# Will this change to a Trainium2 kernel pass its check?

The kernel runs 3 model parts in a row (pythia1b, helium, granmoe) on the 8 cores of one Trainium2 chip. It is written with Tile and Bass and kept as a source tree under src/, which a build step joins into one file. The check builds it, runs it in the instruction-level simulator with the race detector on, and compares the outputs with a reference. The source before the change passes.

## The change

~~~diff
--- a/src/granmoe/body.py
+++ b/src/granmoe/body.py
@@ -7,15 +7,14 @@
 from src.pythia1b import finish as p_finish
 from src.pythia1b import second
 FILL = 2
-def decode(k, lane_1, meanwhile):
+def decode(k, lane_1):
     k.act.preload_act_table_set("natural_log_exp_and_others")
     late, lane_0 = second.down_late(k, (0, 1, 2, 3)), h_finish.fold_on_dve(k, 0)
     values = prepare.sort_values(k)
     squared = project.inputs(k, 6)
     take(lane_1)
     h_body.send_lane(k, 1)
-    meanwhile(k)
-    project.root(k, 7, squared)
+    project.root(k, 4, squared)
     projected = project.products(k, 5)
     take(late, FILL)
     project.keep(k, 5, projected)
@@ -27,13 +26,13 @@
     take(values)
     take(lane_0)
     folded = h_finish.fold(k, 1, 0)
-    attend.sums(k, (6, 7), powers)
+    attend.sums(k, (6, 5), powers)
     halves = [(slice(96 * n, 96 * n + 96), k.a[f"rows_h{n}"][:, :OWN]) for n in range(2)]
     k.pieces_h = to_rows(k, k.a["own_h"], halves, 2, ("act", "dve"), folded, k.folded_h)
-    mixed = attend.mix(k, 5)
+    mixed = attend.mix(k, 1)
     k.part_z = attend.output(k, 4, mixed)
     finish.residual(k, 6)
 def late_rows(k):
-    p_finish.open_late(k, (5, 7))
-    k.pieces_late = p_finish.rows_late(k, (5, 7))
+    p_finish.open_late(k, (5, 0))
+    k.pieces_late = p_finish.rows_late(k, (5, 0))
 
--- a/src/helium/body.py
+++ b/src/helium/body.py
@@ -1,10 +1,12 @@
 from src.common import exchange
 from src.common.exchange import arrival, sent
 from src.common.fold import to_rows
-from src.common.shapes import EARLY
+from src.common.shapes import EARLY, OWN
 from src.helium import down, gate_up, norm
 from src.pythia1b import finish
 DOWN_BANKS = (0, 1, 2, 3)
+EARLY_BANK = 7
+LAST_BANK = 7
 def squares(k, lane):
     norm.squares(k, lane, sent(k, "part_b0"), sent(k, "part_b1"))
 def inputs(k):
@@ -15,7 +17,9 @@
 def gate_and_up(k):
     k.joined, k.gated = [None] * 7, [None] * 7
     k.act.preload_act_table_set("natural_log_exp_and_others")
+    opened = finish.residual(k, "early", EARLY_BANK)
     filled = gate_up.together(k, (0, 1, 2))
+    folded_early = finish.fold_early(k, EARLY_BANK, opened)
     norm.root(k, 1)
     k.act.preload_act_table_set("silu_and_others")
     gate_up.scale(k, 0, filled)
@@ -23,19 +27,21 @@
     for f in range(4):
         gate_up.join(k, f)
         gate_up.scale(k, f + 2, filled if f == 0 else gate_up.single(k, f + 2))
+        if f == 1:
+            early_rows(k, folded_early)
     gate_up.join(k, 4)
     gate_up.join(k, 5)
     gate_up.scale(k, 6, gate_up.single(k, 6))
     gate_up.join(k, 6)
     k.gate_up_done = k.now("pe")
+def early_rows(k, folded):
+    (k.piece_early,) = to_rows(k, k.a["own_early"], [(slice(0, EARLY), k.a["rows_early"][:, :OWN])], EARLY_BANK, ("act",), folded)
 def down_first(k):
     for d in range(3):
         down.product(k, d, DOWN_BANKS[d], range(6))
-    opened = finish.residual(k, "early", 4)
     for d in range(8):
-        bank = DOWN_BANKS[d % 4]
+        bank = LAST_BANK if d == 7 else DOWN_BANKS[d % 4]
         down.keep_part(k, d, bank, down.product(k, d, bank, range(6, 7) if d < 3 else range(7)), "act")
-    k.folded_early = finish.fold_early(k, 4, opened)
 def down_lane(k, lane):
     for n, d in enumerate(range(8 + lane, 16, 2)):
         bank = DOWN_BANKS[n % 4]
@@ -44,6 +50,4 @@
 def send_lane(k, lane):
     send = exchange.lane_of(k.a["send_h"], lane)
     exchange.scatter(k, f"part_h{lane}", send, k.a[f"recv_h{lane}"], k.now("act"), k.now("dve"), arrival(k, "gated"))
-def early_rows(k):
-    (k.piece_early,) = to_rows(k, k.a["own_early"], [(slice(0, EARLY), k.a["piece_early"])], 5, ("act",), k.folded_early)
 
--- a/src/pythia1b/plan.py
+++ b/src/pythia1b/plan.py
@@ -29,16 +29,15 @@
     ("recv_y0", "act", 6144, (P, 8, HALF), BF16, "down_b", "gate_up"),
     ("recv_y1", "act", 9216, (P, 8, HALF), BF16, "down_b", "gate_up"),
     ("send_early", "w1", 56832, (P, TILES, EARLY), BF16, "down_b", "hdown"),
-    ("recv_early", "act", 16896, (P, 8, 2 * EARLY), BF16, "down_b", "hdown"),
+    ("recv_early", "act", 16896, (P, 8, 2 * EARLY), BF16, "down_b", "gate_up"),
     ("send_late", "w1", 26624, (P, TILES, LATE), BF16, "hdown", "decode"),
     ("recv_late", "w1", 42496, (P, 8, 2 * LATE), BF16, "hdown", "decode"),
     ("own_b", "const", 4096, (P, 2, HALF), BF16, "down_b", "decode"),
-    ("own_early", "const", 4864, (P, 2, EARLY), BF16, "hdown", "decode"),
+    ("own_early", "const", 4864, (P, 2, EARLY), BF16, "gate_up", "gate_up"),
     ("fold_tmp", "act", 12288, (P, 2, 2 * EARLY), F32, "down_b", "decode"),
     ("piece_b", "act", 67712, (96, 2, OWN), BF16, "down_a", "hdown"),
-    ("piece_early", "w1", 37376, (P, OWN), BF16, "hdown", "decode"),
     ("rows_b", "act", 36864, (96, 2, 2048), BF16, "down_a", "gate_up"),
-    ("rows_early", "w1", 28672, (P, 2048), BF16, "hdown", "final"),
+    ("rows_early", "act", 45056, (P, 2048), BF16, "gate_up", "gate_up"),
     ("rows_late", "w1", 32768, (LATE, 2048), BF16, "hdown", "final"),
     ("gains", "const", 0, (P, 88), F32, "front", "final"),
     ("rows_8", "const", 4096, (9, 1024), BF16, "front", "front"),
--- a/src/schedule.py
+++ b/src/schedule.py
@@ -20,18 +20,18 @@
         layer_two(k)
         finish_first(k, section)
         store.rows_landed(k, section, "rows_b")
+        store.rows_landed(k, section, "rows_early")
     store.prompt_b(k)
+    store.prompt_early(k)
     with k.open("second") as section:
         forget_first(k)
         end_of_layer_two(k)
         layer_three(k)
-        store.rows_landed(k, section, "rows_early")
         section.finish("rows_h0", k.pieces_h[0])
         section.finish("rows_h1", k.pieces_h[1])
         section.finish("g_part recv_z", k.part_z)
         section.finish("g_rows", k.residual_kept)
         section.finish("rows_late", *k.pieces_late)
-    store.prompt_early(k)
     stored(k, "rows_h0", store.helium_0)
     stored(k, "rows_h1", store.helium_1)
     stored(k, "rows_late", store.prompt_late)
@@ -51,7 +51,6 @@
     section.finish("hid_a", k.hid_ready[0, 7])
     section.finish("mix_t", k.mixed)
     section.finish("own_b", k.folded_b)
-    section.finish("own_early", k.folded_early)
     section.finish("f_q f_k f_v", k.weights_folded)
     section.finish("keys_t", k.keys_repeated)
     section.finish("recv_y0 recv_y1", k.h_in_ready[1, 7])
@@ -64,7 +63,7 @@
     section.finish_loads("g_wo")
 def forget_first(k):
     k.hid_ready, k.joined = {key: None for key in k.hid_ready}, [None] * 7
-    k.mixed = k.folded_early = k.keys_repeated = k.cleared = k.kept = None
+    k.mixed = k.keys_repeated = k.cleared = k.kept = None
 def stored(k, rows, out):
     with k.open(rows) as section:
         store.rows_landed(k, section, rows)
@@ -103,6 +102,7 @@
     h_body.inputs(k)
     exchange.signal(k, "read", k.kept, *k.squared, k.h_in_ready[1, 7])
     h_body.gate_and_up(k)
+    exchange.to_root(k, [from_first_columns(k, "rows_early", k.piece_early, arrival(k, "y1"))])
     exchange.signal(k, "gated", k.gate_up_done)
     prepare.clear_parts(k)
     h_body.down_first(k)
@@ -111,14 +111,10 @@
     k.stream.feed(g_load.past(k, "v_past", "v_stage"))
     take(h_body.down_lane(k, 0))
     h_body.send_lane(k, 0)
-    h_body.early_rows(k)
-def early_rows_to_root(k):
-    early = exchange.Job("rows_early", [row_transfer(k.a["piece_early"], k.a["rows_early"])], (k.piece_early, arrival(k, "gated")))
-    exchange.to_root(k, [early])
 def layer_three(k):
     lane_1 = h_body.down_lane(k, 1)
     take(lane_1, 2)
-    g_body.decode(k, lane_1, early_rows_to_root)
+    g_body.decode(k, lane_1)
     second.send_late(k, k.late_parts, arrival(k, "gated"))
     g_body.late_rows(k)
     z = exchange.Job("z", [(lambda rank: k.a["recv_z"][:, rank, :], k.a["g_part"])], (k.part_z,), from_root=False)
~~~

## Review

The diff calls from_first_columns and exchange.to_root in src/schedule.py with rows_early, piece_early and the arrival y1. Where are from_first_columns, row_transfer, to_root, rows_landed, and every use of rows_early, own_early and recv_early in src?

~~~text
$ grep -rnE 'from_first_columns|row_transfer|to_root|rows_landed|_early|rows_early|prompt_early' src
src/schedule.py:2:from src.common.exchange import arrival, row_transfer, sent
src/schedule.py:22:        store.rows_landed(k, section, "rows_b")
src/schedule.py:28:        store.rows_landed(k, section, "rows_early")
src/schedule.py:34:    store.prompt_early(k)
src/schedule.py:54:    section.finish("own_early", k.folded_early)
src/schedule.py:67:    k.mixed = k.folded_early = k.keys_repeated = k.cleared = k.kept = None
src/schedule.py:70:        store.rows_landed(k, section, rows)
src/schedule.py:92:    second.down_early(k, range(0, 16, 2))
src/schedule.py:94:    halves = [row_transfer(k.a["piece_b"][:, n, :], k.a["rows_b"][:, n]) for n in range(2)]
src/schedule.py:95:    exchange.to_root(k, [exchange.Job("rows_b", halves, (*k.pieces_b, arrival(k, "y1")))])
src/schedule.py:96:    second.send_early(k)
src/schedule.py:115:def early_rows_to_root(k):
src/schedule.py:116:    early = exchange.Job("rows_early", [row_transfer(k.a["piece_early"], k.a["rows_early"])], (k.piece_early, arrival(k, "gated")))
src/schedule.py:117:    exchange.to_root(k, [early])
src/schedule.py:121:    g_body.decode(k, lane_1, early_rows_to_root)
src/schedule.py:125:    rows = [from_first_columns(k, f"rows_h{n}", k.pieces_h[n]) for n in range(2)]
src/schedule.py:126:    exchange.to_root(k, [*rows, z, from_first_columns(k, "rows_late", *k.pieces_late)])
src/schedule.py:127:def from_first_columns(k, rows, *ready):
src/schedule.py:128:    return exchange.Job(rows, [row_transfer(k.a[rows][:, :OWN], k.a[rows])], ready, from_root=False)
src/common/exchange.py:24:def to_root(k, jobs):
src/common/exchange.py:68:def row_transfer(piece, rows):
src/common/store.py:4:def rows_landed(k, section, rows, *more):
src/common/store.py:12:def prompt_early(k):
src/common/store.py:13:    _rows(k, k.outs[0][:EARLY, :], k.a["rows_early"])
src/pythia1b/plan.py:31:    ("send_early", "w1", 56832, (P, TILES, EARLY), BF16, "down_b", "hdown"),
src/pythia1b/plan.py:32:    ("recv_early", "act", 16896, (P, 8, 2 * EARLY), BF16, "down_b", "hdown"),
src/pythia1b/plan.py:36:    ("own_early", "const", 4864, (P, 2, EARLY), BF16, "hdown", "decode"),
src/pythia1b/plan.py:39:    ("piece_early", "w1", 37376, (P, OWN), BF16, "hdown", "decode"),
src/pythia1b/plan.py:41:    ("rows_early", "w1", 28672, (P, 2048), BF16, "hdown", "final"),
src/pythia1b/finish.py:32:def fold_early(k, bank, opened):
src/pythia1b/finish.py:33:    k.hold(k.dve, arrival(k, "part_early"))
src/pythia1b/finish.py:34:    take(sum_parts(k, k.a["recv_early"]))
src/pythia1b/second.py:39:def down_early(k, tiles):
src/pythia1b/second.py:41:        mlp.down_tiles(k, [d, d + 1], 0, EARLY_TOKENS, (5, 6, 7, 4)[d // 2 % 4], k.a["send_early"][:, d : d + 2, :])
src/pythia1b/second.py:42:def send_early(k):
src/pythia1b/second.py:43:    exchange.scatter(k, "part_early", both_lanes(k.a["send_early"]), k.a["recv_early"], k.now("act"), arrival(k, "y1"))
src/helium/body.py:38:    k.folded_early = finish.fold_early(k, 4, opened)
src/helium/body.py:48:    (k.piece_early,) = to_rows(k, k.a["own_early"], [(slice(0, EARLY), k.a["piece_early"])], 5, ("act",), k.folded_early)
~~~

The grep showed from_first_columns at src/schedule.py:127-128 building a job with from_root=False, while the old early job at line 116 left the default; to_root and row_transfer lie in src/common/exchange.py:24 and 68. What does from_root change in the transfers, semaphores and counts there?

~~~text
$ cat -n src/common/exchange.py | sed -n '1,80p'
1	from typing import NamedTuple
2	from concourse.libnrt import PhysicalAddress
3	from concourse.replica_groups import get_dma_mask_from_physical, logical_to_physical_core_id
4	from src.common.order import Mark
5	from src.common.shapes import CORES, OWN
6	NODE_CORES, ALL_ENGINES = 128, 16
7	class Port:
8	    def __init__(self, k, name):
9	        self.arrived, self.sent = (k.tc.alloc_semaphore(f"{kind}_{name}") for kind in ("arrived", "sent"))
10	        self.total, self.own = 0, k.pool.remote_dma_broadcast_local_sem_inc
11	def _open(k, name, after):
12	    port = k.ports[name] = Port(k, name)
13	    k.hold(k.pool, *after)
14	    return port
15	def _send(k, name, out, in_, after, **pattern):
16	    port = _open(k, name, after)
17	    inst = k.pool.remote_dma_broadcast_einops(out, in_, port.arrived, port.sent, **pattern)
18	    port.total = inst.ins.remote_sem_inc()
19	class Job(NamedTuple):
20	    name: str
21	    transfers: list
22	    after: tuple
23	    from_root: bool = True
24	def to_root(k, jobs):
25	    ports = [Port(k, job.name) for job in jobs]
26	    for port, job in zip(ports, jobs):
27	        senders = range(0 if job.from_root else 1, CORES)
28	        port.total, port.own = sum(_engines(r) for r in senders) * len(job.transfers), ALL_ENGINES * len(job.transfers)
29	        k.ports[job.name] = port
30	    for arm in k.pool.switch_core_id(n=NODE_CORES):
31	        rank = arm.logical % CORES
32	        root = PhysicalAddress.from_phys(logical_to_physical_core_id(arm.logical - rank))
33	        mask = get_dma_mask_from_physical(arm.pa.phys, root.phys)
34	        assert mask.bit_count() == _engines(rank)
35	        for port, job in zip(ports, jobs):
36	            for mark in job.after:
37	                k.pool.wait_ge(mark.sem, mark.value)
38	            sent = 0
39	            if rank or job.from_root:
40	                for to, source in job.transfers:
41	                    k.pool.remote_dma(to(rank), source, port.arrived, port.sent, root.pnc, root.rid, mask)
42	                    sent += _engines(rank)
43	            if rank:
44	                k.pool.sem_inc(port.arrived, port.total)
45	            if sent < port.own:
46	                k.pool.sem_inc(port.sent, port.own - sent)
47	def all_sent(k):
48	    for name in k.ports:
49	        k.hold(k.pool, sent(k, name))
50	def _engines(rank):
51	    return ALL_ENGINES if rank < CORES // 2 else 8
52	def arrival(k, name):
53	    return Mark(k.ports[name].arrived, k.ports[name].total, None)
54	def sent(k, name):
55	    return Mark(k.ports[name].sent, k.ports[name].own, None)
56	def signal(k, name, *after):
57	    port = _open(k, name, after)
58	    inst = k.pool.remote_sem_update_broadcast(port.arrived, port.sent)
59	    port.total = inst.ins.remote_sem_inc()
60	def scatter(k, name, send, recv, *after):
61	    _send(k, name, recv, send, after, rearrange="R p S t -> S p R t")
62	def lane_of(ap, lane):
63	    return ap.rearrange("p (i j) t -> p j i t", j=2)[:, lane]
64	def both_lanes(ap):
65	    return ap.rearrange("p (i j) t -> p i (j t)", j=2)
66	def gather(k, name, mine, every, *after):
67	    _send(k, name, every, mine, after, repeat="R p f -> S p R f")
68	def row_transfer(piece, rows):
69	    return lambda rank: rows[:, rank * OWN : (rank + 1) * OWN], piece
~~~

Lines 24-46 show that from_root=False skips the send of rank 0, still waits every mark of job.after, and pads sent; the sender waits only local marks. What do the section ends in src/schedule.py finish?

~~~text
$ cat -n src/schedule.py | sed -n '1,80p'
1	from src.common import consts, exchange, store, vectors
2	from src.common.exchange import arrival, row_transfer, sent
3	from src.common.kit import take
4	from src.common.shapes import OWN
5	from src.granmoe import body as g_body
6	from src.granmoe import finish as g_finish
7	from src.granmoe import load as g_load
8	from src.granmoe import prepare
9	from src.granmoe import project
10	from src.helium import body as h_body
11	from src.helium import load as h_load
12	from src.pythia1b import load, norm, prompt, second
13	def run(k):
14	    with k.open("constants", ends=("pool",)):
15	        consts.emit(k)
16	        norm.constants(k)
17	        prepare.constants(k)
18	    with k.open("first") as section:
19	        layer_one(k)
20	        layer_two(k)
21	        finish_first(k, section)
22	        store.rows_landed(k, section, "rows_b")
23	    store.prompt_b(k)
24	    with k.open("second") as section:
25	        forget_first(k)
26	        end_of_layer_two(k)
27	        layer_three(k)
28	        store.rows_landed(k, section, "rows_early")
29	        section.finish("rows_h0", k.pieces_h[0])
30	        section.finish("rows_h1", k.pieces_h[1])
31	        section.finish("g_part recv_z", k.part_z)
32	        section.finish("g_rows", k.residual_kept)
33	        section.finish("rows_late", *k.pieces_late)
34	    store.prompt_early(k)
35	    stored(k, "rows_h0", store.helium_0)
36	    stored(k, "rows_h1", store.helium_1)
37	    stored(k, "rows_late", store.prompt_late)
38	    with k.open("final"):
39	        g_finish.fold(k, 1)
40	        exchange.all_sent(k)
41	    store.decoded(k)
42	def finish_first(k, section):
43	    section.finish("hid_b", k.keys_read)
44	    section.finish("h_hid h_root", k.joined[6])
45	    section.finish("h_down w_o w_down", k.now("pe"))
46	    for bank in k.banks[:4]:
47	        section.finish(f"bank{bank.number}", *bank.free)
48	    section.finish("x w_v w_q w_k h_a h_m w_up", k.up_done)
49	    section.finish("w_gate h_up_lo h_up_hi h_in0 h_in1 recv_b0 recv_b1", k.gate_up_done)
50	    section.finish("k_past", k.keys_read)
51	    section.finish("hid_a", k.hid_ready[0, 7])
52	    section.finish("mix_t", k.mixed)
53	    section.finish("own_b", k.folded_b)
54	    section.finish("own_early", k.folded_early)
55	    section.finish("f_q f_k f_v", k.weights_folded)
56	    section.finish("keys_t", k.keys_repeated)
57	    section.finish("recv_y0 recv_y1", k.h_in_ready[1, 7])
58	    section.finish("y_last", k.kept)
59	    section.finish("send_h recv_x", k.now("act"))
60	    section.finish("recv_z", k.parts_cleared)
61	    section.finish("g_x g_mix", k.cleared)
62	    section.finish("x_own", k.small["rest"].now())
63	    section.finish("rows_2", k.small["biases"].now())
64	    section.finish_loads("g_wo")
65	def forget_first(k):
66	    k.hid_ready, k.joined = {key: None for key in k.hid_ready}, [None] * 7
67	    k.mixed = k.folded_early = k.keys_repeated = k.cleared = k.kept = None
68	def stored(k, rows, out):
69	    with k.open(rows) as section:
70	        store.rows_landed(k, section, rows)
71	    out(k)
72	def layer_one(k):
73	    for sp_half, act_half in zip(load.prompt(k, 0), load.prompt(k, 1)):
74	        k.stream.load(k.sp, *sp_half)
75	        k.stream.load(k.act, *act_half)
76	    vectors.load_gains(k)
77	    vectors.load_small(k)
78	    k.stream.feed(load.projections(k) + load.up(k) + load.out(k))
79	    vectors.load_own(k)
80	    k.stream.feed(g_load.projections(k) + g_load.past(k, "k_past", "k_past"))
~~~

Lines 24-46 of src/common/exchange.py show that each sender waits on marks of its own core before writing the root's memory, so rows_early at act 45056 depends on who lived there. src/pythia1b/plan.py sets the placement. Which tiles share those bytes, and until which phase?

~~~text
$ cat -n src/pythia1b/plan.py | sed -n '1,70p'
1	from src.common.arena import BF16, F32
2	from src.common.shapes import EARLY, HALF, LATE, OWN, P, T, TILES
3	BUFFERS = [
4	    ("x", "w1", 0, (P, 3, 2048), BF16, "front", "front"),
5	    ("w_v", "w1", 12288, (P, 2, 2048), BF16, "front", "qk"),
6	    ("w_q", "w1", 20480, (P, 2, 2048), BF16, "front", "qk"),
7	    ("w_k", "w1", 28672, (P, 2, 2048), BF16, "front", "qk"),
8	    ("h_a", "w1", 36864, (P, TILES, T), BF16, "front", "qk"),
9	    ("h_m", "w1", 49280, (P, TILES, T), BF16, "front", "up"),
10	    ("w_up", "w2", 0, (P, 2, 8192), BF16, "front", "up"),
11	    ("w_o", "w3", 0, (P, 2, 2048), BF16, "front", "decode"),
12	    ("w_down", "w3", 8192, (P, 8, 2048), BF16, "front", "decode"),
13	    ("hid_b", "act", 0, (P, 8, HALF), BF16, "attend", "down_b"),
14	    ("hid_a", "act", 3072, (P, 8, HALF), BF16, "up", "decode"),
15	    ("q_t", "act", 6144, (P, 2, T), BF16, "qk", "attend"),
16	    ("k_t", "act", 7680, (P, 2, T), BF16, "qk", "attend"),
17	    ("trig_raw", "act", 9216, (32, 2, T // 32, 32), BF16, "front", "qk"),
18	    ("junk", "act", 12288, (P, 2048), BF16, "front", "front"),
19	    ("v_r", "act", 13824, (P, 3, OWN), BF16, "qk", "attend"),
20	    ("probs", "act", 11520, (P, 3, T), BF16, "attend", "attend"),
21	    ("probs_t", "act", 9216, (P, 3, T), BF16, "attend", "attend"),
22	    ("mix_t", "act", 15360, (P, 2, T), BF16, "attend", "decode"),
23	    ("rope_tab", "act", 16896, (64, 2, T), BF16, "front", "attend"),
24	    ("rope_tmp", "act", 18432, (64, 2, T), F32, "attend", "attend"),
25	    ("x_own", "act", 66176, (P, 3, OWN), BF16, "front", "decode"),
26	    ("send_b", "act", 21504, (P, TILES, HALF), BF16, "down_b", "down_a"),
27	    ("recv_b0", "act", 27648, (P, 8, HALF), BF16, "front", "down_a"),
28	    ("recv_b1", "act", 30720, (P, 8, HALF), BF16, "front", "down_a"),
29	    ("recv_y0", "act", 6144, (P, 8, HALF), BF16, "down_b", "gate_up"),
30	    ("recv_y1", "act", 9216, (P, 8, HALF), BF16, "down_b", "gate_up"),
31	    ("send_early", "w1", 56832, (P, TILES, EARLY), BF16, "down_b", "hdown"),
32	    ("recv_early", "act", 16896, (P, 8, 2 * EARLY), BF16, "down_b", "hdown"),
33	    ("send_late", "w1", 26624, (P, TILES, LATE), BF16, "hdown", "decode"),
34	    ("recv_late", "w1", 42496, (P, 8, 2 * LATE), BF16, "hdown", "decode"),
35	    ("own_b", "const", 4096, (P, 2, HALF), BF16, "down_b", "decode"),
36	    ("own_early", "const", 4864, (P, 2, EARLY), BF16, "hdown", "decode"),
37	    ("fold_tmp", "act", 12288, (P, 2, 2 * EARLY), F32, "down_b", "decode"),
38	    ("piece_b", "act", 67712, (96, 2, OWN), BF16, "down_a", "hdown"),
39	    ("piece_early", "w1", 37376, (P, OWN), BF16, "hdown", "decode"),
40	    ("rows_b", "act", 36864, (96, 2, 2048), BF16, "down_a", "gate_up"),
41	    ("rows_early", "w1", 28672, (P, 2048), BF16, "hdown", "final"),
42	    ("rows_late", "w1", 32768, (LATE, 2048), BF16, "hdown", "final"),
43	    ("gains", "const", 0, (P, 88), F32, "front", "final"),
44	    ("rows_8", "const", 4096, (9, 1024), BF16, "front", "front"),
45	    ("rows_1", "const", 352, (4, P), BF16, "front", "front"),
46	    ("rows_2", "act", 68736, (15, OWN), BF16, "front", "decode"),
47	    ("pick_biases", "act", 69248, (3, P), BF16, "front", "decode"),
48	    ("bias", "const", 928, (P, 20), F32, "front", "final"),
49	    ("stats", "const", 1024, (P, 3, 24), F32, "front", "front"),
50	    ("moments", "const", 1312, (P, 3, 2), F32, "front", "front"),
51	    ("norm_scale", "const", 1344, (P, 3), F32, "front", "front"),
52	    ("act_sums", "const", 1376, (P, 4), F32, "front", "front"),
53	    ("row_max", "const", 1408, (P, 3, 2), F32, "front", "down_a"),
54	    ("row_sum", "const", 1440, (P, 3, 2), F32, "front", "down_a"),
55	]
56	GAIN_A, BIAS_A, GAIN_M, BIAS_M, GAIN_H, GAIN_G = 0, 16, 32, 48, 64, 80
57	B_Q, B_K, B_V, B_O, B_DOWN, B_UP, B_OUT = 0, 2, 4, 6, 8, 10, 18
~~~

src/pythia1b/plan.py:41 and the diff show rows_early moving from w1 28672 to act 45056, living only in gate_up; lines 13-39 there list no other start near 45056, and src/schedule.py:54 still finishes own_early before the change. Which tiles of the other plans cover act from 13000 to 49999 or const 4096 onward, and where is the phase order?

~~~text
$ grep -rnE '"act", (1[3-9]|[234][0-9])[0-9]{3},|"const", [45][0-9]{3}|PHASES|STAGES|"hdown", "mix"|"front", "(qk|start)", "attend"' src
src/common/arena.py:6:PHASES = ("front", "qk", "attend", "up", "down_b", "down_a", "gate_up", "hdown", "decode", "final")
src/common/arena.py:15:        self.span = range(PHASES.index(first), PHASES.index(last) + 1)
src/pythia1b/plan.py:19:    ("v_r", "act", 13824, (P, 3, OWN), BF16, "qk", "attend"),
src/pythia1b/plan.py:22:    ("mix_t", "act", 15360, (P, 2, T), BF16, "attend", "decode"),
src/pythia1b/plan.py:23:    ("rope_tab", "act", 16896, (64, 2, T), BF16, "front", "attend"),
src/pythia1b/plan.py:24:    ("rope_tmp", "act", 18432, (64, 2, T), F32, "attend", "attend"),
src/pythia1b/plan.py:26:    ("send_b", "act", 21504, (P, TILES, HALF), BF16, "down_b", "down_a"),
src/pythia1b/plan.py:27:    ("recv_b0", "act", 27648, (P, 8, HALF), BF16, "front", "down_a"),
src/pythia1b/plan.py:28:    ("recv_b1", "act", 30720, (P, 8, HALF), BF16, "front", "down_a"),
src/pythia1b/plan.py:32:    ("recv_early", "act", 16896, (P, 8, 2 * EARLY), BF16, "down_b", "hdown"),
src/pythia1b/plan.py:35:    ("own_b", "const", 4096, (P, 2, HALF), BF16, "down_b", "decode"),
src/pythia1b/plan.py:36:    ("own_early", "const", 4864, (P, 2, EARLY), BF16, "hdown", "decode"),
src/pythia1b/plan.py:40:    ("rows_b", "act", 36864, (96, 2, 2048), BF16, "down_a", "gate_up"),
src/pythia1b/plan.py:44:    ("rows_8", "const", 4096, (9, 1024), BF16, "front", "front"),
src/granmoe/plan.py:6:    ("k_past", "act", 36864, (ROWS, SEQS, LANES * HEAD), BF16, "front", "down_b"),
src/granmoe/plan.py:7:    ("v_stage", "act", 36864, (ROWS, SEQS, LANES * HEAD), BF16, "hdown", "decode"),
src/granmoe/plan.py:9:    ("g_wq", "act", 49152, (P, TILES, 2 * HEAD), BF16, "front", "up"),
src/granmoe/plan.py:14:    ("keys_t", "act", 49152, (P, PAIRS, COLUMNS), BF16, "down_b", "decode"),
src/helium/plan.py:9:    ("h_sq", "act", 21504, (P, 2, 8, HALF), BF16, "gate_up", "gate_up"),
src/helium/plan.py:10:    ("h_in0", "act", 27648, (P, 8, HALF), BF16, "gate_up", "gate_up"),
src/helium/plan.py:11:    ("h_in1", "act", 30720, (P, 8, HALF), BF16, "gate_up", "gate_up"),
src/helium/plan.py:13:    ("h_root", "act", 14336, (P, HALF), F32, "gate_up", "gate_up"),
src/helium/plan.py:14:    ("h_tmp0", "act", 33792, (P, 2, HALF), F32, "gate_up", "gate_up"),
src/helium/plan.py:15:    ("h_tmp1", "act", 35328, (P, 2, HALF), F32, "gate_up", "gate_up"),
src/helium/plan.py:16:    ("send_h", "act", 21504, (P, TILES, HALF), BF16, "hdown", "decode"),
src/helium/plan.py:17:    ("send_x", "const", 5632, (P, 192), BF16, "hdown", "decode"),
src/helium/plan.py:18:    ("recv_h0", "act", 27648, (P, 8, HALF), BF16, "hdown", "decode"),
src/helium/plan.py:19:    ("recv_h1", "act", 30720, (P, 8, HALF), BF16, "hdown", "decode"),
src/helium/plan.py:22:    ("own_h", "act", 14336, (P, 2, HALF), BF16, "decode", "decode"),
~~~

The grep gave the phase order at src/common/arena.py:6 and, at src/granmoe/plan.py:6-7, k_past and v_stage both starting at act 36864; v_stage begins in hdown, right after rows_early's gate_up. The widths need SEQS, LANES and HEAD. What are those values, and where are rows_landed, _rows, open, finish and feed defined?

~~~text
$ grep -rnE '^[A-Z, _0-9]*\b(SEQS|LANES|HEAD|EARLY|OWN)\b[A-Z, _0-9]* = |def (rows_landed|_rows|open|finish|finish_loads|hold|now|feed|load|sum_parts|to_rows|residual|together|single|keep_part|prompt_b|past|keys_read)\b|keys_read =|class ' src
src/common/kit.py:7:class Kit:
src/common/kit.py:20:    def open(self, name, ends=("pe", "act", "dve")):
src/common/kit.py:22:    def hold(self, engine, *marks):
src/common/kit.py:30:    def now(self, engine):
src/common/arena.py:10:class Buffer:
src/common/arena.py:20:class Arena:
src/common/stream.py:3:class Stream:
src/common/stream.py:7:    def load(self, queue, name, out, in_, *after):
src/common/stream.py:16:    def feed(self, loads, *after):
src/common/order.py:3:class Mark(NamedTuple):
src/common/order.py:7:class Count:
src/common/order.py:14:    def now(self):
src/common/order.py:16:class Bank:
src/common/order.py:19:class Past(dict):
src/common/order.py:22:class Section:
src/common/order.py:25:    def finish(self, names, *marks):
src/common/order.py:28:    def finish_loads(self, names):
src/common/order.py:69:def hold(k, engine, marks):
src/common/vectors.py:9:def _rows(k, groups):
src/common/fold.py:7:def sum_parts(k, recv):
src/common/fold.py:16:def to_rows(k, own, pieces, bank, engines, *ready):
src/common/exchange.py:7:class Port:
src/common/exchange.py:19:class Job(NamedTuple):
src/common/shapes.py:6:EARLY, LATE = 128, 64
src/common/shapes.py:8:OWN = 256
src/common/store.py:4:def rows_landed(k, section, rows, *more):
src/common/store.py:8:def _rows(k, out, rows):
src/common/store.py:10:def prompt_b(k):
src/pythia1b/config.py:2:HEAD = 256
src/pythia1b/config.py:8:LANES = 8
src/pythia1b/finish.py:11:def residual(k, part, bank):
src/granmoe/config.py:1:SEQS = 24
src/granmoe/config.py:4:LANES = 4
src/granmoe/config.py:8:HEAD = 64
src/granmoe/finish.py:5:def residual(k, bank):
src/granmoe/prepare.py:28:    k.keys_read = k.done("pe", last)
src/granmoe/load.py:3:def past(k, name, to):
src/build.py:43:class Module:
src/build.py:112:            self.edit(n.lineno, line.index(n.name.encode(), line.index(b"class " if isinstance(n, ast.ClassDef) else b"def ", n.col_offset) + 4), n.name, self.prefix + n.name)
src/build.py:158:def load(name):
(43 lines in all)
~~~

SEQS 24, LANES 4 and HEAD 64 (src/granmoe/config.py) in two-byte elements give 24*4*64*2 = 12288, so k_past and v_stage span 36864 to 49152, over rows_early's 45056 to 49152. src/common/store.py:4-13 reads rows_early out. What do rows_landed and prompt_early wait for, and on which queue do they store?

~~~text
$ cat -n src/common/store.py | sed -n '1,40p'
1	from src.common.exchange import arrival
2	from src.common.shapes import EARLY, HALF
3	from src.granmoe.config import PADDED, SEQS
4	def rows_landed(k, section, rows, *more):
5	    k.hold(k.sp, arrival(k, rows), *more)
6	    k.sp.clobber_nop([k.sp.lower_ap(k.a[rows])])
7	    section.finish(rows, k.done("sp", k.sp.nop()))
8	def _rows(k, out, rows):
9	    k.sp.dma_start(out=out, in_=rows, cond=k.is_root)
10	def prompt_b(k):
11	    _rows(k, k.outs[0][HALF:, :].rearrange("(n p) d -> p n d", p=96), k.a["rows_b"])
12	def prompt_early(k):
13	    _rows(k, k.outs[0][:EARLY, :], k.a["rows_early"])
14	def prompt_late(k):
15	    _rows(k, k.outs[0][EARLY:HALF, :], k.a["rows_late"])
16	def helium_0(k):
17	    _rows(k, k.outs[1][:96, :], k.a["rows_h0"])
18	def helium_1(k):
19	    _rows(k, k.outs[1][96:, :], k.a["rows_h1"])
20	def decoded(k):
21	    for i in range(4):
22	        (k.act, k.sp)[i % 2].dma_start(out=k.outs[2][:, 256 * i : 256 * i + 256], in_=k.a["g_out"][PADDED * i : PADDED * i + SEQS, :])
~~~

Lines 4-13 of src/common/store.py show the sp engine waiting for the arrival, then a clobber nop and a finish mark; the store itself is a sp DMA outside the section. Whether the v_stage load at act 36864 waits for that store depends on Section in src/common/order.py. How does a section carry waits across its edges?

~~~text
$ cat -n src/common/order.py | sed -n '1,80p'
1	from typing import NamedTuple
2	ENGINES = ("pe", "act", "dve", "pool", "sp")
3	class Mark(NamedTuple):
4	    sem: object
5	    value: int
6	    section: str | None
7	class Count:
8	    def __init__(self, k, name, step=1):
9	        self.k, self.sem, self.step, self.value = k, k.tc.alloc_semaphore(name), step, 0
10	    def mark(self, inst):
11	        inst.then_inc(self.sem, self.step)
12	        self.value += self.step
13	        return self.now()
14	    def now(self):
15	        return Mark(self.sem, self.value, self.k.section.name)
16	class Bank:
17	    def __init__(self, number):
18	        self.number, self.free = number, ()
19	class Past(dict):
20	    def __missing__(self, name):
21	        return None
22	class Section:
23	    def __init__(self, k, name, ends):
24	        self.k, self.name, self.ends, self.finished = k, name, ends, {}
25	    def finish(self, names, *marks):
26	        for name in names.split():
27	            self.finished[name] = marks
28	    def finish_loads(self, names):
29	        for name in names.split():
30	            self.finished[name] = self.k.stream.marks(name)
31	    def __enter__(self):
32	        k = self.k
33	        assert k.section is None
34	        k.section, k.seen = self, {}
35	        for count in k.all_counts():
36	            count.value = 0
37	        for bank in k.banks:
38	            bank.free = ()
39	        k.a.touched.clear()
40	        k.loaded = Past()
41	        self.done = {}
42	        k.tc.no_sync_barrier()
43	        self.critical = k.tc.tile_critical(name=self.name, done=self.done)
44	        self.critical.__enter__()
45	        return self
46	    def __exit__(self, kind, value, trace):
47	        k = self.k
48	        if kind is None:
49	            self.list_done()
50	        k.section = None
51	        stop = self.critical.__exit__(kind, value, trace)
52	        if kind is None:
53	            k.tc.no_sync_barrier()
54	        return stop
55	    def list_done(self):
56	        k = self.k
57	        ends = [k.counts[name].now() for name in self.ends if k.counts[name].value]
58	        lists = {(m.sem, m.value): [] for marks in self.finished.values() for m in marks}
59	        free = {f"bank{b.number}": b.free for b in k.banks}
60	        for name in sorted(k.a.touched):
61	            marks = self.finished.get(name) or free.get(name) or ends
62	            for mark in marks:
63	                assert mark.section == self.name, f"{name}: finished at a mark of section {mark.section}"
64	                lists.setdefault((mark.sem, mark.value), []).append(k.a.whole(name))
65	        for c in k.all_counts():
66	            if c.value:
67	                lists.setdefault((c.sem, c.value), [])
68	        self.done.update(lists)
69	def hold(k, engine, marks):
70	    for mark in marks:
71	        if mark is None:
72	            continue
73	        assert mark.section in (None, k.section.name), f"a mark of section {mark.section} is waited for in {k.section.name}"
74	        key = (id(engine), id(mark.sem))
75	        if k.seen.get(key, 0) < mark.value:
76	            engine.wait_ge(mark.sem, mark.value)
77	            k.seen[key] = mark.value
~~~

Section lists one set of marks per name (lines 25-27, 61); rows_landed overwrites them for rows_early with the sp mark, and its arrival counts ranks 1-7 only. Open: root's own act piece unseen by sp; banks 7, 4, 5, 1, 0; k_past reads before remote writes; v_stage after the store; pool blocking. Which lines of src/schedule.py order the v_stage load and the pool?

~~~text
$ cat -n src/schedule.py | sed -n '80,130p'
80	    k.stream.feed(g_load.projections(k) + g_load.past(k, "k_past", "k_past"))
81	    prompt.projections(k, prompt.front(k))
82	    k.stream.feed(h_load.gate(k) + h_load.up_low(k), k.k_filled)
83	    prompt.attention_and_up(k)
84	    k.hold(k.pool, k.softmax_done)
85	    project.clear(k)
86	    second.up_first_half(k)
87	    k.stream.feed(h_load.up_high(k), k.up_done)
88	    second.down_second_half(k)
89	    second.turn_keys(k)
90	    k.folded_b = [second.gather_half_b(k, lane) for lane in range(2)][-1]
91	    prepare.repeat_keys(k)
92	    second.down_early(k, range(0, 16, 2))
93	    second.turn_half_b(k, second.RESIDUAL_BANK)
94	    halves = [row_transfer(k.a["piece_b"][:, n, :], k.a["rows_b"][:, n]) for n in range(2)]
95	    exchange.to_root(k, [exchange.Job("rows_b", halves, (*k.pieces_b, arrival(k, "y1")))])
96	    second.send_early(k)
97	    k.stream.feed(h_load.down(k) + g_load.output(k), arrival(k, "y1"), sent(k, "y1"), sent(k, "rows_b"))
98	    project.keep_residual(k)
99	    prepare.load_library(k)
100	    h_body.squares(k, 0)
101	    h_body.squares(k, 1)
102	def layer_two(k):
103	    h_body.inputs(k)
104	    exchange.signal(k, "read", k.kept, *k.squared, k.h_in_ready[1, 7])
105	    h_body.gate_and_up(k)
106	    exchange.signal(k, "gated", k.gate_up_done)
107	    prepare.clear_parts(k)
108	    h_body.down_first(k)
109	    exchange.gather(k, "x", k.a["send_x"], k.a["recv_x"], k.shared, arrival(k, "read"))
110	def end_of_layer_two(k):
111	    k.stream.feed(g_load.past(k, "v_past", "v_stage"))
112	    take(h_body.down_lane(k, 0))
113	    h_body.send_lane(k, 0)
114	    h_body.early_rows(k)
115	def early_rows_to_root(k):
116	    early = exchange.Job("rows_early", [row_transfer(k.a["piece_early"], k.a["rows_early"])], (k.piece_early, arrival(k, "gated")))
117	    exchange.to_root(k, [early])
118	def layer_three(k):
119	    lane_1 = h_body.down_lane(k, 1)
120	    take(lane_1, 2)
121	    g_body.decode(k, lane_1, early_rows_to_root)
122	    second.send_late(k, k.late_parts, arrival(k, "gated"))
123	    g_body.late_rows(k)
124	    z = exchange.Job("z", [(lambda rank: k.a["recv_z"][:, rank, :], k.a["g_part"])], (k.part_z,), from_root=False)
125	    rows = [from_first_columns(k, f"rows_h{n}", k.pieces_h[n]) for n in range(2)]
126	    exchange.to_root(k, [*rows, z, from_first_columns(k, "rows_late", *k.pieces_late)])
127	def from_first_columns(k, rows, *ready):
128	    return exchange.Job(rows, [row_transfer(k.a[rows][:, :OWN], k.a[rows])], ready, from_root=False)
~~~

Lines 97 and 111 show that the v_stage feed carries no extra wait, while loads after rows_b wait for its sent; the job at 127-128 has rows_early[:, :OWN] as source, inside v_stage's bytes 36864-49152 in the partitions that v_stage has. In src/common/stream.py, which queue and which waits does a fed load get?

~~~text
$ cat -n src/common/stream.py | sed -n '1,50p'
1	from src.common.order import Count
2	SLOTS = 8
3	class Stream:
4	    def __init__(self, k):
5	        self.k, self.next = k, 0
6	        self.slots = [Count(k, f"stream_{n}", step=16) for n in range(SLOTS)]
7	    def load(self, queue, name, out, in_, *after):
8	        k, slot = self.k, self.slots[self.next % SLOTS]
9	        self.next += 1
10	        k.hold(queue, *after)
11	        if slot.value:
12	            k.hold(queue, slot.now())
13	        k.loaded[name] = slot.mark(queue.dma_start(out=out, in_=in_))
14	    def marks(self, name):
15	        return [mark for part, mark in self.k.loaded.items() if part.rstrip("0123456789") == name]
16	    def feed(self, loads, *after):
17	        for name, out, in_ in loads:
18	            self.load(self.k.sp, name, out, in_, *after)
~~~

src/common/stream.py:7-18 puts fed loads on sp with slot waits and the marks passed as after; the v_stage feed passes none, so no sent wait for rows_early comes from there. src/common/order.py:68 hands the release lists to tile_critical through done. Where does the library say what each listed tile waits for?

~~~text
$ grep -rnE 'tile_critical|no_sync_barrier|clobber_nop' docs
(library or docs, not printed)
~~~

The grep pointed to docs/trainium-docs/programming-models/02-tile.md:118-180, where line 140 opens the section of the done example. Two pieces remain without a wait: root's own columns, and sender columns under v_stage. What does done make a later section or DMA wait for, per tile or per section?

~~~text
$ cat -n docs/trainium-docs/programming-models/02-tile.md | sed -n '118,181p'
(library or docs, not printed)
~~~

Lines 137-157 and 168-169 of 02-tile.md showed that later code that depends on the section's use of a listed tile waits for that tile's value, so rows_early is freed by the sp mark alone and truth of that value is the kernel's duty. Open: bank users in src/helium/gate_up.py and src/granmoe/project.py, and k_past reads before y1. Does the race detector flag the unordered reads of rows_early?

## Verdict

1. The change moves rows_early to act 45056-49152, drops piece_early, and sends the pieces of ranks 1-7 from rows_early[:, :OWN] with from_root=False, storing before section second.
2. Before: piece_early and rows_early lay in w1, apart from v_stage, and the root also sent its piece by DMA, so its arrival covered every column.
3. v_stage takes 24*4*64*2 = 12288 bytes from act 36864, up to 49152, hence the byte range 45056-49152 of rows_early in the partitions that v_stage has. The v_stage feed (src/schedule.py:111) passes no mark; src/common/stream.py:10-13 adds only slot waits.
4. rows_landed (src/common/store.py:4-7) waits only for the arrival and finishes rows_early at that sp mark; done= frees the tile at that value.
5. Ranks 1-7 raise their own arrived count at once (src/common/exchange.py:43-44), after issuing the DMA, not after its completion. Completion shows in sent, which this call leaves out. The v_stage load may overwrite the source during the transfer: this weighs most and likely fires.
6. On the root, arrived counts ranks 1-7 only (line 27); the pool's wait for piece_early does not reach sp, so the store may read columns that act is still writing: likely fires too.
7. Pool order: the new job waits for piece_early and y1, with part_early sent earlier (line 96); a cycle is unlikely.
8. Open: banks 7, 4, 5, 1 and 0, and whether y1 follows k_past's readers on the root. Neither was read; they weigh less.

Forecast: data race.

## The check

~~~text
tile_stack_pythia1b_helium_granmoe.py: 42 modules, 1681 lines
E   concourse.bass_interp.WorkerRaceCondition: Worker process crashed during simulation: 2 (exit code 1), 3 (exit code 1), 4 (exit code 1), 5 (exit code 1), 6 (exit code 1), 7 (exit code 1), 8 (exit code 1)
E   Worker 2 raised bass_rust.RaceCondition: Single-core race (core 1)
E   WRITE(timed_kernel/v_stage_3901) without proper synchronization with prior op READ(timed_kernel/rows_early_2926) that updates sent_rows_early to 16, but this WRITE only waited on sent_rows_early >= 0. The prior op reads the source of core 1's remote-DMA group 8: 0 of 1 directions arrived. Both are SDMA packets (numbered per (queue, engine) ring, over the whole run, in the order their producers registered them): prior is packets on hostgen queue block 1 (after this core's REBASE #1) engines 0,1,2,3,4,5,6,7,8,9,10,11,12,13,14,15 (#8 on engine 0); current is packets on HWDGE queue of SP (qSPDynamicHW) engines 0,1,2,3,4,5,6,7,8,9,10,11,12,13,14,15 (#54 on engine 0): different DMA queues, and nothing but a waited semaphore orders packets across queues. Remedy: wait the earlier DMA's semaphore before issuing the later one.
E   Prior Instruction I-3086 :  PL RemoteDMAHostgenTriggerAnt wait:S[arrived_y1]>=16 out=[dt.bfloat16@timed_kernel/rows_early_2926_set+256:[[2048, 128], [1, 256]]] in=[dt.bfloat16@timed_kernel/rows_early_2926_set:[[2048, 128], [1, 256]]] local_sem_update=SyncUpdate(sync_type='semaphore', id=133, ant_name='sent_rows_early', update_mode='sem-add-imm', update_value=16, update_reg=None) dma_engine_masks=[65535] alu_ops=[0] n_srcs=[1] n_dsts=[1] dst_core_ids=[4] dst_routing_ids=[0] dst_write_sems=[132] dst_write_sem_names=['arrived_rows_early'] src_core_ids=[256] src_read_sems=[256] src_read_sem_names=['']  layer=timed_kernel
E   Current Instruction I-3902 :  SP DMACopy wait:S[DMAHW0_88]>=16 out=[dt.bfloat16@timed_kernel/v_stage_3901_set:[[6144, 80], [256, 24], [1, 256]]] in=[dt.bfloat16@granmoe_v_past_set:[[256, 80], [20480, 24], [1, 256]]] queue=qSPDynamicHW mode=Copy oob_is_err=True cce_op=AluOpType.bypass single_packet=False ant_dge_precooked=True  update:S[stream_2]+=16 layer=timed_kernel
E   Prior READ AP: PhysicalAccessPattern(ap=[[2048, 128], [1, 256]], offset=0, dtype=dt.bfloat16, dynamic_ap_info=None, memref='timed_kernel/rows_early_2926', memsetref='timed_kernel/rows_early_2926_set', shape_register=None, bass_ap=None)
E   Current WRITE AP: PhysicalAccessPattern(ap=[[6144, 80], [256, 24], [1, 256]], offset=0, dtype=dt.bfloat16, dynamic_ap_info=None, memref='timed_kernel/v_stage_3901', memsetref='timed_kernel/v_stage_3901_set', shape_register=None, bass_ap=None)
E   Shadow view of prior READ:1457
E   Shadow view of current WRITE:690
E   Prior Instruction Traceback:
E     File "test_sim_stack_pythia1b_helium_granmoe.py", line 1161, in test_tile_stack_pythia1b_helium_granmoe
E       _rtest()
E     File "test_sim_stack_pythia1b_helium_granmoe.py", line 867, in test_tile_stack_pythia1b_helium_granmoe
E       _ret = tile_stack_pythia1b_helium_granmoe_kernel(tc, ins, outs)
E     File "src/main.py:23, in tile_stack_pythia1b_helium_granmoe_kernel
E       schedule__run(k)
E     File "src/schedule.py:20, in schedule__run
E       schedule__layer_two(k)
E     File "src/schedule.py:105, in schedule__layer_two
E       common_exchange__to_root(k, [schedule__from_first_columns(k, "rows_early", k.piece_early, common_exchange__arrival(k, "y1"))])
E     File "src/common/exchange.py:41, in common_exchange__to_root
E       k.pool.remote_dma(to(rank), source, port.arrived, port.sent, root.pnc, root.rid, mask)
E   Current Instruction Traceback:
E     File "test_sim_stack_pythia1b_helium_granmoe.py", line 1161, in test_tile_stack_pythia1b_helium_granmoe
E       _rtest()
E     File "test_sim_stack_pythia1b_helium_granmoe.py", line 867, in test_tile_stack_pythia1b_helium_granmoe
E       _ret = tile_stack_pythia1b_helium_granmoe_kernel(tc, ins, outs)
E     File "src/main.py:23, in tile_stack_pythia1b_helium_granmoe_kernel
E       schedule__run(k)
E     File "src/schedule.py:28, in schedule__run
E       schedule__end_of_layer_two(k)
E     File "src/schedule.py:111, in schedule__end_of_layer_two
E       k.stream.feed(granmoe_load__past(k, "v_past", "v_stage"))
E     File "src/common/stream.py:18, in feed
E       self.load(self.k.sp, name, out, in_, *after)
E     File "src/common/stream.py:13, in load
E       k.loaded[name] = slot.mark(queue.dma_start(out=out, in_=in_))
E   caused by RuntimeError: in instruction I-3902: OpDebugInfo(OpDebugInfoData { op_name: None, tensorizer_id: None, filename: Some("tile_stack_pythia1b_helium_granmoe.py"), lineno: Some(159), bass_funcname: Some("common_stream__Stream.load"), kernel_name: Some("test_tile_stack_pythia1b_helium_granmoe:timed_kernel"), 
E   (The other workers' errors are in this exception's `raised`, and on stderr.)
1 failed
~~~

## Finding the cause

The detector did flag it: on core 1 the v_stage DMA overwrites rows_early, having waited only for sent_rows_early >= 0, while the remote DMA still reads its source. Does check.log name any other race, for instance on worker 1, the root, at its own rows_early columns?

~~~text
$ grep -rnE 'raised|without proper synchronization|^E? *(concourse|bass_rust)\.|Race' check.log
34:bass_rust.RaceCondition: Single-core race (core 2)
96:bass_rust.RaceCondition: Single-core race (core 4)
158:bass_rust.RaceCondition: Single-core race (core 1)
220:bass_rust.RaceCondition: Single-core race (core 5)
282:bass_rust.RaceCondition: Single-core race (core 3)
344:bass_rust.RaceCondition: Single-core race (core 7)
406:bass_rust.RaceCondition: Single-core race (core 6)
464:E   concourse.bass_interp.WorkerRaceCondition: Worker process crashed during simulation: 2 (exit code 1), 3 (exit code 1), 4 (exit code 1), 5 (exit code 1), 6 (exit code 1), 7 (exit code 1), 8 (exit code 1)
465:E   Worker 2 raised bass_rust.RaceCondition: Single-core race (core 1)
466:E   WRITE(timed_kernel/v_stage_3901) without proper synchronization with prior op READ(timed_kernel/rows_early_2926) that updates sent_rows_early to 16, but this WRITE only waited on sent_rows_early >= 0. The prior op reads the source of core 1's remote-DMA group 8: 0 of 1 directions arrived. Both are SDMA packets 
508:E   (The other workers' errors are in this exception's `raised`, and on stderr.)
~~~

check.log names a race on each of cores 1 to 7; the lines shown give the pair, v_stage over rows_early, for core 1 only and name no race on core 0. Does a wait of sp for the sent semaphore of rows_early, placed ahead of the clobber nop in rows_landed, order both the sender's source read and the root's own columns?

On core 1, and likely on cores 2 to 7, the v_stage load (src/schedule.py:111, src/common/stream.py:13) overwrites rows_early while the remote DMA of src/common/exchange.py:41 still reads rows_early[:, :OWN]. The change placed rows_early at act 45056, inside v_stage's 36864-49152, and made it the source of its own transfer. rows_landed (src/common/store.py:5-7) waits only for arrived_rows_early, which each non-root core raises itself at line 44 of exchange.py right after issuing the DMA; completion is counted in sent_rows_early, which sp never waits for before the finish mark. The call of rows_landed for rows_early that the change added to section first leaves out that wait. On the root, the padding of sent at line 46 follows the pool's wait for piece_early, so sent also covers its own columns.

~~~diff
--- a/src/schedule.py
+++ b/src/schedule.py
@@ -20,7 +20,7 @@
         layer_two(k)
         finish_first(k, section)
         store.rows_landed(k, section, "rows_b")
-        store.rows_landed(k, section, "rows_early")
+        store.rows_landed(k, section, "rows_early", sent(k, "rows_early"))
     store.prompt_b(k)
     store.prompt_early(k)
     with k.open("second") as section:
~~~

The check likely passes: sp waits for sent_rows_early >= 16 on each core before the finish mark of rows_early, so the v_stage load and the root's store follow the source reads and the root's own act write. Bank orders that were not read remain the likeliest source of another failure.

~~~text
tile_stack_pythia1b_helium_granmoe.py: 42 modules, 1681 lines
Relative error of output 0 in the simulator: 4.123e-03
Relative error of output 1 in the simulator: 4.885e-03
Relative error of output 2 in the simulator: 4.939e-03
1 passed
~~~

## Why

The change places rows_early at act 45056 to 49152, inside v_stage's byte range (36864 to 49152), and ranks 1 to 7 send rows_early[:, :OWN] from there. Those ranks raise arrived_rows_early themselves right after issuing the remote DMA (src/common/exchange.py:41-44); its source read updates sent_rows_early, says the report. rows_landed made sp wait only for arrived, so the v_stage load could overwrite the source. The failing run names this pair on core 1, and check.log a race on each of cores 2 to 7; with sent(k, "rows_early") in the rows_landed call the check passed. Whether the root's store also raced with its act write, the runs do not isolate.

In these runs, loading v_stage over rows_early's sent columns failed behind the self-raised arrived count and held once sp also waited for sent.

Read before the verdict: src/common/exchange.py:1-80, src/schedule.py:1-80, src/pythia1b/plan.py:1-70, src/common/store.py:1-40, src/common/order.py:1-80, src/schedule.py:80-130, src/common/stream.py:1-50, docs/trainium-docs/programming-models/02-tile.md:118-181.
